# Will this change to a Trainium2 kernel pass its check?

The kernel runs 3 model parts in a row (whispe, codegen350, persimmon) on the 8 cores of one Trainium2 chip. It is written with Tile and Bass and kept as a source tree under src/, which a build step joins into one file. The check builds it, runs it in the instruction-level simulator with the race detector on, and compares the outputs with a reference. The source before the change passes.

## The change

~~~diff
--- a/src/codegen350/tables.py
+++ b/src/codegen350/tables.py
@@ -1,30 +1,28 @@
 from src.common.types import BF
 SEMS = ("tb_tp", "tb_ev", "tb_mm", "tb_out")
 def pe_turn(k):
-    k.pe.wait_ge(k.s["ln_ea"], 1)
-    k.pe.wait_ge(k.s["ln_eb"], 1)
     k.pe.wait_ge(k.s["c_ld2"], 16 * 5)
-    out = k.bank[2][:].bitcast(BF)
+    out = k.bank[6][:].bitcast(BF)
     for i, name in enumerate(("cos", "sin")):
         for m in range(4):
             at = 512 * i + 128 * m
             tp = k.pe.transpose(out[0:16, at:at + 128], k.t[name][:, m], k.t["ident"][:])
     tp.then_inc(k.s["tb_tp"], 1)
-def act_turned(k):
-    k.act.wait_ge(k.s["tb_tp"], 1)
-    k.act.wait_ge(k.s["c_pool"], 12)
-    src = k.bank[2][:].bitcast(BF)
-    for i, name in enumerate(("cosT", "sinT")):
-        out = k.t[name][0:16, :].rearrange("a (p m) -> a m p", m=4)
-        k.act.copy(out, src[0:16, 512 * i:512 * i + 512].rearrange("a (m p) -> a m p", m=4)).then_inc(k.s["tb_ev"], 1)
+def act_turned(k, i):
+    if i == 0:
+        k.act.wait_ge(k.s["tb_tp"], 1)
+        k.act.wait_ge(k.s["c_pool"], 12)
+    src = k.bank[6][0:16, 256 * i:256 * i + 256].bitcast(BF)
+    out = k.t[("cosT", "sinT")[i]][0:16, :].rearrange("a (p m) -> a m p", m=4)
+    k.act.copy(out, src.rearrange("a (m p) -> a m p", m=4)).then_inc(k.s["tb_ev"], 1)
 def pe_spread(k):
     spread = k.t["spread"][:].rearrange("p h x i e -> p (h x i e)")
     k.pe.wait_ge(k.s["c_pool"], 19)
     k.pe.wait_ge(k.s["tb_ev"], 2)
-    k.pe.matmul(k.bank[2][:], spread[0:17], k.t["cosT"][0:17, :], start=True, stop=True).then_inc(k.s["tb_mm"], 1)
-    k.pe.matmul(k.bank[3][:], spread[0:16], k.t["sinT"][0:16, :], start=True, stop=True).then_inc(k.s["tb_mm"], 1)
+    k.pe.matmul(k.bank[6][:], spread[0:17], k.t["cosT"][0:17, :], start=True, stop=True).then_inc(k.s["tb_mm"], 1)
+    k.pe.matmul(k.bank[7][:], spread[0:16], k.t["sinT"][0:16, :], start=True, stop=True).then_inc(k.s["tb_mm"], 1)
 def dve_tables(k):
     for i, name in enumerate(("ctab", "stab")):
         k.dve.wait_ge(k.s["tb_mm"], i + 1)
-        k.dve.tensor_copy(k.t[name][:], k.bank[2 + i][:]).then_inc(k.s["tb_out"], 1)
+        k.dve.tensor_copy(k.t[name][:], k.bank[6 + i][:]).then_inc(k.s["tb_out"], 1)
 
--- a/src/common/consts.py
+++ b/src/common/consts.py
@@ -2,7 +2,7 @@
 from src.common.types import ALU, AX
 NEG = -(2.0 ** 100)
 LOADED = (16 * 5, 16 * 10, 16 * 5)
-BANK = (6, 3, 0)
+BANK = (6, 4, 0)
 SEMS = ("c_pool", "c_ld0", "c_ld1", "c_ld2", "c_cols", "c_vec", "c_sel")
 IDENT, FILLED, SHAPED = 2, 12, 19
 def _row(k, queue, dst, name, sem):
--- a/src/main.py
+++ b/src/main.py
@@ -37,12 +37,12 @@
         with tc.tile_critical(name="first", done=done):
             first.emit(k, loads)
             done |= ends.first(k, places)
-        for g in (0, 1):
-            f1.store(k, g)
+        f1.store(k, 0)
         done = {}
         with tc.tile_critical(name="second", done=done):
             second.emit(k, loads)
             done |= ends.second(k)
+        f1.store(k, 1)
         for j in (0, 1):
             f2.store(k, j)
         done = {}
--- a/src/persimmon/plan.py
+++ b/src/persimmon/plan.py
@@ -3,7 +3,7 @@
 PLACES = {
     "own3": Place(B, (128, 8, 32), BF, "hand3", "mlp3"),
     "nall3": Place(B + KB, (128, 8, 8, 32), BF, "hand3", "mlp3"),
-    "hT3": Place(B + 5 * KB, (128, 16, 256), BF, "mlp3", "mlp3"),
+    "hT3": Place(A + 9 * KB, (128, 16, 256), BF, "hand3", "mlp3"),
     "rl0": Place(B + 13 * KB, (128, 256), F32, "mlp3", "mlp3"),
     "rl1": Place(B + 14 * KB, (128, 256), F32, "mlp3", "mlp3"),
     "hid3": Place(B + 15 * KB, (128, 8, 2, 128), BF, "mlp3", "mlp3"),
--- a/src/persimmon/up.py
+++ b/src/persimmon/up.py
@@ -1,6 +1,7 @@
 from src.common.plan import COL
 from src.common.types import ACT, ALU
 from src.persimmon.config import HIDDEN
+BANKS = (6, 7, 4, 5)
 SEMS = ("u3_gb", "u3_mm", "u3_rl", "u3_sq")
 REMOTE = ("r_e6a", "r_e6b")
 def dve_gain(k):
@@ -13,7 +14,13 @@
             out = k.t["hT3"][:, n].rearrange("p (m r i) -> p m r i", m=2, r=8)
             k.dve.tensor_scalar(out, src, vf[:, g + n:g + n + 1], vf[:, b + n:b + n + 1], ALU.mult, ALU.add).then_inc(k.s["u3_gb"], 1)
 def pe(k, tile):
-    out = k.bank[4 + tile % 4][:, 0:256]
+    out = k.bank[BANKS[tile % 4]][:, 0:256]
+    if tile == 0:
+        k.pe.wait_ge(k.s["y0_a"], 1)
+        k.pe.wait_ge(k.s["y0_b"], 1)
+    if tile == 2:
+        k.pe.wait_ge(k.s["y1_a"], 1)
+        k.pe.wait_ge(k.s["y1_b"], 1)
     if tile >= 4:
         k.pe.wait_ge(k.s["u3_sq"], tile - 3)
     for x in range(16):
@@ -27,10 +34,10 @@
     if tile >= 2:
         k.act.wait_ge(k.s["u3_sq"], tile - 1)
     k.act.wait_ge(k.s["u3_mm"], tile + 1)
-    k.act.activation(k.t[f"rl{tile % 2}"][:], k.bank[4 + tile % 4][:, 0:256], ACT.Relu, bias=k.t["vf"][:, b:b + 1]).then_inc(k.s["u3_rl"], 1)
+    k.act.activation(k.t[f"rl{tile % 2}"][:], k.bank[BANKS[tile % 4]][:, 0:256], ACT.Relu, bias=k.t["vf"][:, b:b + 1]).then_inc(k.s["u3_rl"], 1)
 def dve_square(k, tile):
     b = COL["persimmon_b_up"] + tile
     k.dve.wait_ge(k.s["u3_rl"], tile + 1)
     out = k.t["hid3"][:, tile].rearrange("p m t -> p (m t)")
-    k.dve.scalar_tensor_tensor(out, k.bank[4 + tile % 4][:, 0:256], k.t["vf"][:, b:b + 1], k.t[f"rl{tile % 2}"][:], ALU.add, ALU.mult).then_inc(k.s["u3_sq"], 1)
+    k.dve.scalar_tensor_tensor(out, k.bank[BANKS[tile % 4]][:, 0:256], k.t["vf"][:, b:b + 1], k.t[f"rl{tile % 2}"][:], ALU.add, ALU.mult).then_inc(k.s["u3_sq"], 1)
 
--- a/src/schedule/ends.py
+++ b/src/schedule/ends.py
@@ -1,6 +1,6 @@
 from src.common import arena
 SECOND = (
-    "hid2 wd2 wo2 mixT2 part0 part1 land20 land21 land22 land23 sel ones ident bd2 y0 y10 y11 half vf own3 nall3 hT3 hid3 "
+    "hid2 wd2 wo2 mixT2 part0 part1 land20 land21 land22 land23 sel ones ident bd2 y0 y10 y11 half vf x1h x1l land14 land15 bd1 own3 nall3 hT3 hid3 "
     "lm_st lm_mv lm_ve lm_rs lm_nb lm_n wu30 wu31 wu32 wu33 rl0 rl1 wd33"
 )
 THIRD = "hid3 wd30 wd31 wd32 wd33 part0 part1 part2 part3 land30 land31 land32 land33 ones bd3 ident y11 sel y20 y21 got20 got21"
@@ -13,20 +13,21 @@
     return {(k.s[f"p{i}"], v): [k.t[f"part{i}"][:]] for i, v in values.items()}
 def first(k, places):
     t = k.t
-    done = {(k.s["end1"], 4): _all(k, places, "start", "mlp2", but=("land20", "land21", "wd33")) + [k.d["y00"][:, :], k.d["y01"][:, :]]}
+    done = {(k.s["end1"], 4): _all(k, places, "start", "mlp2", but=("land20", "land21", "wd33", "y10", "y11", "hT3")) + [k.d["y00"][:, :]]}
     done |= {(k.s["w8"], 16): [t["wu30"][:]], (k.s["w9"], 16): [t["wu31"][:]], (k.s["w0"], 64): [t["wu32"][:]], (k.s["w1"], 32): [t["wu33"][:]]}
     done |= {(k.s["w2"], 32): [t["wd30"][:]], (k.s["w3"], 32): [t["wd31"][:]], (k.s["w4"], 32): [t["wd32"][:]], (k.s["w5"], 64): [t["wo2"][:]]}
     done |= _parts(k, {0: 32, 1: 32, 2: 32, 3: 32})
-    done |= {(k.s["sent"], 16 * 10): [t["y0"][:], t["own2"][:]]}
+    done |= {(k.s["sent"], 16 * 9): [t["y0"][:], t["own2"][:]]}
     done |= {(k.s["r_hello"], 16): [t["hello"][:]]}
-    done |= {(k.s["r_y00"], 16): [k.d["y00"][:, :]], (k.s["r_y01"], 16): [k.d["y01"][:, :]]}
+    done |= {(k.s["r_y00"], 16): [k.d["y00"][:, :]]}
     return done
 def second(k):
     t = k.t
-    done = {(k.s["end2"], 4): _listed(k, SECOND, range(8)) + [k.d["y10"][:, :], k.d["y11"][:, :]]}
+    done = {(k.s["end2"], 4): _listed(k, SECOND, range(8)) + [k.d[n][:, :] for n in ("y01", "y10", "y11")]}
     done |= {(k.s["w5"], 16): [t["wd33"][:]]}
     done |= _parts(k, {0: 16, 1: 16})
-    done |= {(k.s["sent"], 16 * 4): [t["y10"][:], t["y11"][:]]}
+    done |= {(k.s["sent"], 16 * 5): [t["y0"][:], t["y10"][:], t["y11"][:]]}
+    done |= {(k.s["r_y01"], 16): [k.d["y01"][:, :]]}
     done |= {(k.s["r_y10"], 16): [k.d["y10"][:, :]], (k.s["r_y11"], 16): [k.d["y11"][:, :]]}
     return done
 def third(k):
--- a/src/schedule/first.py
+++ b/src/schedule/first.py
@@ -50,8 +50,7 @@
     k.pool.wait_ge(k.s["r_e4b"], 16)
     for q in (4, 5):
         mlp.pool_part(k, q, f"e3{q}", f"land1{q}")
-    for g in (0, 1):
-        f1.pool_collect(k, g)
+    f1.pool_collect(k, 0)
     for q in (6, 7):
         mlp.pool_part(k, q, f"e5{m2.PIECES[q][0]}", f"land2{m2.PIECES[q][0]}")
 def dve(k):
@@ -72,8 +71,8 @@
     n1.lift(k, 5)
     consts.dve_sel(k)
     q1.dve_values(k, 1)
+    consts.dve_columns(k, 1)
     a1.dve(k)
-    consts.dve_columns(k, 1)
     u0, u1 = o1.NORM
     own.dve_stats(k, u0)
     own.dve_moments(k, u0)
@@ -86,11 +85,12 @@
     own.dve_lift(k, u1)
     o1.dve_low(k, 1)
     consts.dve_columns(k, 2)
-    tb.dve_tables(k)
     for g in (0, 1):
         mlp.dve_gain(k, m1.FFN[g])
     for q in range(4):
         mlp.dve_part(k, q, m1.BANKS[q][1])
+        if q == 2:
+            tb.dve_tables(k)
     q2.dve_pads(k)
     own.dve_stats(k, HAND2)
     own.dve_moments(k, HAND2)
@@ -102,7 +102,6 @@
     for n in (0, 1):
         q2.dve_products(k, n)
     q2.dve_values(k)
-    f1.dve_rows(k)
     a2.dve(k)
     for q in (6, 7):
         mlp.dve_part(k, q, m2.PIECES[q][1][1])
@@ -126,22 +125,24 @@
     own.act_keep(k, u1)
     own.act_scale(k, u1)
     own.act_lift(k, u1)
-    tb.act_turned(k)
     for tile in range(4):
         mlp.act_gelu(k, m1.FFN[0], tile)
     for q in range(4):
         mlp.act_part(k, q, m1.BANKS[q][0])
-    for tile in range(4):
+        if q < 2:
+            tb.act_turned(k, q)
+    for tile in (0, 1):
         mlp.act_gelu(k, m1.FFN[1], tile)
     own.act_keep(k, HAND2)
     own.act_scale(k, HAND2)
     own.act_lift(k, HAND2)
+    for tile in (2, 3):
+        mlp.act_gelu(k, m1.FFN[1], tile)
     for q in (4, 5):
         mlp.act_part(k, q, m1.BANKS[q][0])
+    q2.act_values(k)
     for n in (0, 1):
         q2.act_turned(k, n)
-    q2.act_values(k)
-    f1.act_rows(k)
     a2.act(k)
     for tile in range(4):
         mlp.act_gelu(k, m2.FFN, tile)
@@ -162,24 +163,25 @@
     n1.pe_turn(k, 5)
     q1.pe(k, 1)
     q1.pe_values(k, 1)
-    warm.pe(k, 6, 0)
+    k.pe.wait_ge(k.s["q1_vv"], 1)
+    consts.pe_columns(k, 1)
     a1.pe(k)
     k.pe.wait_ge(k.s["a1_mx"], 24)
-    consts.pe_columns(k, 1)
-    o1.pe(k, 0)
+    o1.pe_open(k, 0)
+    a1.pe_last(k, 4)
     o1.pe_open(k, 1)
+    a1.pe_last(k, 5)
+    for i in (0, 1):
+        o1.pe_half(k, 0, i)
     o1.pe_half(k, 1, 0)
-    k.pe.wait_ge(k.s["c_vec"], 3)
     own.pe_turn(k, o1.NORM[0])
     o1.pe_half(k, 1, 1)
+    k.pe.wait_ge(k.s["ln_lo"], 2)
+    consts.pe_columns(k, 2)
     k.pe.wait_ge(k.s["a1_mn"], 6)
     k.pe.wait_ge(k.s["a1_lf"], 6)
     own.pe_turn(k, o1.NORM[1])
-    tb.pe_turn(k)
-    k.pe.wait_ge(k.s["ln_lo"], 2)
-    consts.pe_columns(k, 2)
-    warm.pe(k, 4, 3)
-    tb.pe_spread(k)
+    warm.pe(k, 8, 3)
     big, small = m1.FFN
     k.pe.wait_ge(k.s["ln_lo"], 4)
     k.pe.wait_ge(k.s["ln_ea"], 2)
@@ -190,26 +192,33 @@
             mlp.pe_up(k, big, tile, half)
     k.pe.wait_ge(k.s["w4"], 16)
     k.pe.wait_ge(k.s["ge"], 4)
-    k.pe.wait_ge(k.s["tb_out"], 2)
     k.pe.wait_ge(k.s["c_vec"], 4)
     for q in range(4):
         if q >= 2:
             k.pe.wait_ge(k.s["da"], q - 1)
             k.pe.wait_ge(k.s["db"], q - 1)
         mlp.pe_down(k, big, q, m1.BANKS[q])
-    for tile in range(4):
+        if q == 0:
+            tb.pe_turn(k)
+        if q == 2:
+            tb.pe_spread(k)
+    k.pe.wait_ge(k.s["tb_out"], 2)
+    f1.pe_residual(k, 0)
+    for tile in (0, 1):
         mlp.pe_up(k, small, tile)
-    f1.pe_residual(k, 0)
     f1.pe_sum(k, 0)
+    for tile in (2, 3):
+        mlp.pe_up(k, small, tile)
     k.pe.wait_ge(k.s["da"], 4)
     k.pe.wait_ge(k.s["db"], 4)
+    own.pe_turn(k, HAND2)
     k.pe.wait_ge(k.s["ge"], 8)
     mlp.pe_down(k, small, 0, m1.BANKS[4])
-    own.pe_turn(k, HAND2)
+    warm.pe(k, 3, 4)
     k.pe.wait_ge(k.s["da"], 5)
     k.pe.wait_ge(k.s["db"], 5)
     mlp.pe_down(k, small, 1, m1.BANKS[5])
-    warm.pe(k, 10, 4)
+    warm.pe(k, 3, 4)
     k.pe.wait_ge(k.s["da"], 6)
     k.pe.wait_ge(k.s["db"], 6)
     k.pe.wait_ge(k.s["w5"], 64)
@@ -220,14 +229,10 @@
     for n in (0, 1):
         q2.pe_rotate(k, n)
     q2.pe_values(k)
+    mlp.pe_up(k, m2.FFN, 1)
+    a2.pe_first_scores(k)
     k.pe.wait_ge(k.s["ln_na"], 3)
     k.pe.wait_ge(k.s["ln_nc"], 3)
-    f1.pe_residual(k, 1)
-    f1.pe_sum(k, 1)
-    mlp.pe_up(k, m2.FFN, 1)
-    a2.pe_first_scores(k)
-    k.pe.wait_ge(k.s["y0_a"], 1)
-    k.pe.wait_ge(k.s["y0_b"], 1)
     mlp.pe_up(k, m2.FFN, 2)
     a2.pe_block(k, 0)
     mlp.pe_up(k, m2.FFN, 3)
--- a/src/schedule/second.py
+++ b/src/schedule/second.py
@@ -1,15 +1,17 @@
 from src.codegen350 import finish as f2
 from src.codegen350 import mlp as m2
-from src.common import mlp, stream
+from src.common import mlp, stream, warm
 from src.common import ownnorm as own
 from src.persimmon import up as u3
 from src.schedule.common import end
+from src.whispe import finish as f1
 def pool(k):
     for q in (8, 9):
         mlp.pool_part(k, q, f"e5{m2.PIECES[q][0]}", f"land2{m2.PIECES[q][0]}")
     own.pool_rstd(k, f2.HAND3)
     own.pool_gather_halves(k, f2.HAND3, "e6", "nall3")
     k.pool.wait_ge(k.s["r_e6b"], 16)
+    f1.pool_collect(k, 1)
     for j in (1, 0):
         f2.pool_collect(k, j)
 def dve(k):
@@ -19,8 +21,9 @@
     own.dve_moments(k, f2.HAND3)
     own.dve_scale(k, f2.HAND3)
     own.dve_lift(k, f2.HAND3)
+    f1.dve_rows(k)
+    f2.dve_rows(k)
     u3.dve_gain(k)
-    f2.dve_rows(k)
     for tile in range(8):
         u3.dve_square(k, tile)
 def act(k):
@@ -29,6 +32,7 @@
     own.act_keep(k, f2.HAND3)
     own.act_scale(k, f2.HAND3)
     own.act_lift(k, f2.HAND3)
+    f1.act_rows(k)
     f2.act_rows(k)
     for tile in range(8):
         u3.act_relu(k, tile)
@@ -37,13 +41,14 @@
         m2.pe_down(k, q)
     f2.pe_residual(k, 1)
     f2.pe_sum(k, 1)
-    own.pe_turn(k, f2.HAND3)
     k.pe.wait_ge(k.s["da"], 10)
     k.pe.wait_ge(k.s["db"], 10)
+    f1.pe_residual(k, 1)
+    f1.pe_sum(k, 1)
+    own.pe_turn(k, f2.HAND3)
     f2.pe_residual(k, 0)
     f2.pe_sum(k, 0)
-    k.pe.wait_ge(k.s["y1_a"], 1)
-    k.pe.wait_ge(k.s["y1_b"], 1)
+    warm.pe(k, 8, 3)
     for tile in range(8):
         u3.pe(k, tile)
 def emit(k, loads):
--- a/src/whispe/attention.py
+++ b/src/whispe/attention.py
@@ -1,4 +1,5 @@
 from src.common import softmax as sm
+from src.common import warm
 from src.whispe.config import Attn as C
 SEMS = sm.sems(C)
 def pe(k):
@@ -6,7 +7,10 @@
     k.pe.wait_ge(k.s["q1_vv"], 2)
     k.pe.wait_ge(k.s["q1_pad"], 5)
     sm.pe_scores(k, C, 0)
+    warm.pe(k, 8, 5)
     sm.pe_scores(k, C, 1)
+    warm.pe(k, 5, 5)
+    k.pe.wait_ge(k.s["c_vec"], 3)
     for b in (0, 1, 2):
         sm.pe_rows(k, C, b)
         if b < 2:
@@ -22,9 +26,9 @@
                 sm.pe_mix(k, C, 2 * b - 1)
         if b:
             sm.pe_turn(k, C, 2 * b - 1)
-    for n in (4, 5):
-        sm.pe_mix(k, C, n)
-        sm.pe_turn(k, C, n)
+def pe_last(k, n):
+    sm.pe_mix(k, C, n)
+    sm.pe_turn(k, C, n)
 def dve(k):
     for n in (0, 1, 2, 3):
         sm.dve_max(k, C, n)
--- a/src/whispe/plan.py
+++ b/src/whispe/plan.py
@@ -30,8 +30,8 @@
         "mixR10": Place(_b + 1536, (128, 8, 64), BF, "attn1", "out1"),
         "mixR11": Place(_b + 2560, (128, 8, 32), BF, "attn1", "out1"),
         "xo": Place(_b + 3 * KB, (96, 1024), BF, "start", "out1"),
-        "x1h": Place(_b + 5 * KB, (96, 1024), BF, "out1", "hand2"),
-        "x1l": Place(_b + 7 * KB, (96, 1024), BF, "out1", "hand2"),
+        "x1h": Place(_b + 5 * KB, (96, 1024), BF, "out1", "hand3"),
+        "x1l": Place(_b + 7 * KB, (96, 1024), BF, "out1", "hand3"),
         "ln_n": Place(_b + 9 * KB, (96, 1024), BF, "out1", "hand2"),
         "own10": Place(_b + 11 * KB, (128, 8, 64), BF, "out1", "mlp1"),
         "own11": Place(_b + 12 * KB, (128, 8, 32), BF, "out1", "mlp1"),
@@ -45,6 +45,6 @@
         "ln_rs": Place(_b + 31 * KB + 128, (96, 8), F32, "out1", "hand2"),
         "ln_nb": Place(_b + 31 * KB + 160, (96, 8), F32, "out1", "hand2"),
     }
-    | {f"land1{q}": Place(_b + 32 * KB + 2 * KB * q, (128, 1024), BF, "mlp1", "hand2") for q in range(6)}
+    | {f"land1{q}": Place(_b + 32 * KB + 2 * KB * q, (128, 1024), BF, "mlp1", "hand2" if q < 4 else "hand3") for q in range(6)}
 )
 
~~~

## Review

The change moves banks, semaphores, tile places and queue order across three stages of the kernel. The first question is how the unchanged src/schedule/first.py orders the engines, from its first line to line 80, on the pool and vector sides.

~~~text
$ cat -n src/schedule/first.py | sed -n '1,80p'
1	from src.codegen350 import attention as a2
2	from src.codegen350 import finish as f2
3	from src.codegen350 import mlp as m2
4	from src.codegen350 import qkv as q2
5	from src.codegen350 import tables as tb
6	from src.common import consts, exchange, mlp, stream, warm
7	from src.common import ownnorm as own
8	from src.common import softmax as sm
9	from src.schedule.common import HAND2, end
10	from src.whispe import attention as a1
11	from src.whispe import finish as f1
12	from src.whispe import fold
13	from src.whispe import mlp as m1
14	from src.whispe import norm_in as n1
15	from src.whispe import outproj as o1
16	from src.whispe import qkv as q1
17	def sp(k, loads):
18	    for m in (0, 1, 2, 3):
19	        n1.sp_tokens(k, m)
20	    stream.issue(k, loads, 0)
21	    for m in (4, 5):
22	        n1.sp_tokens(k, m)
23	    consts.sp_late(k)
24	    for n in (1, 2, 3, 4):
25	        stream.issue(k, loads, n)
26	    consts.sp_angles(k)
27	    o1.sp_own_rows(k)
28	    for n in range(5, 15):
29	        stream.issue(k, loads, n)
30	def pool(k):
31	    consts.pool_ident(k)
32	    consts.pool_fill(k)
33	    exchange.hello(k)
34	    for m in range(6):
35	        n1.pool_rstd(k, m)
36	    consts.pool_shape(k)
37	    for g in (0, 1):
38	        o1.pool_deal(k, g)
39	    for g in (0, 1):
40	        own.pool_rstd(k, o1.NORM[g])
41	        if g:
42	            k.pool.wait_ge(k.s["r_e20b"], 16)
43	            own.pool_gather(k, o1.NORM[1], "e21", "hall11")
44	        else:
45	            own.pool_gather_halves(k, o1.NORM[0], "e20", "hall10")
46	    for q in range(4):
47	        mlp.pool_part(k, q, f"e3{q}", f"land1{q}")
48	    own.pool_rstd(k, HAND2)
49	    own.pool_gather_halves(k, HAND2, "e4", "hall2")
50	    k.pool.wait_ge(k.s["r_e4b"], 16)
51	    for q in (4, 5):
52	        mlp.pool_part(k, q, f"e3{q}", f"land1{q}")
53	    for g in (0, 1):
54	        f1.pool_collect(k, g)
55	    for q in (6, 7):
56	        mlp.pool_part(k, q, f"e5{m2.PIECES[q][0]}", f"land2{m2.PIECES[q][0]}")
57	def dve(k):
58	    q1.dve_pads(k)
59	    n1.dve_moments(k, 0)
60	    n1.dve_moments(k, 1)
61	    n1.dve_scale(k, 0)
62	    n1.dve_moments(k, 2)
63	    consts.dve_columns(k, 0)
64	    n1.dve_moments(k, 3)
65	    n1.lift(k, 1)
66	    fold.dve(k)
67	    n1.lift(k, 3)
68	    n1.dve_moments(k, 4)
69	    n1.dve_moments(k, 5)
70	    n1.dve_scale(k, 5)
71	    q1.dve_values(k, 0)
72	    n1.lift(k, 5)
73	    consts.dve_sel(k)
74	    q1.dve_values(k, 1)
75	    a1.dve(k)
76	    consts.dve_columns(k, 1)
77	    u0, u1 = o1.NORM
78	    own.dve_stats(k, u0)
79	    own.dve_moments(k, u0)
80	    own.dve_scale(k, u0)
~~~

This read is to find how lines 81 to 160 of src/schedule/first.py order the rest of the vector engine, the activation engine and the start of the tensor engine before the change.

~~~text
$ cat -n src/schedule/first.py | sed -n '81,160p'
81	    own.dve_lift(k, u0)
82	    o1.dve_low(k, 0)
83	    own.dve_stats(k, u1)
84	    own.dve_moments(k, u1)
85	    own.dve_scale(k, u1)
86	    own.dve_lift(k, u1)
87	    o1.dve_low(k, 1)
88	    consts.dve_columns(k, 2)
89	    tb.dve_tables(k)
90	    for g in (0, 1):
91	        mlp.dve_gain(k, m1.FFN[g])
92	    for q in range(4):
93	        mlp.dve_part(k, q, m1.BANKS[q][1])
94	    q2.dve_pads(k)
95	    own.dve_stats(k, HAND2)
96	    own.dve_moments(k, HAND2)
97	    own.dve_scale(k, HAND2)
98	    own.dve_lift(k, HAND2)
99	    for q in (4, 5):
100	        mlp.dve_part(k, q, m1.BANKS[q][1])
101	    mlp.dve_gain(k, m2.FFN)
102	    for n in (0, 1):
103	        q2.dve_products(k, n)
104	    q2.dve_values(k)
105	    f1.dve_rows(k)
106	    a2.dve(k)
107	    for q in (6, 7):
108	        mlp.dve_part(k, q, m2.PIECES[q][1][1])
109	def act(k):
110	    consts.act_early(k)
111	    n1.act_scale(k, 1)
112	    n1.lift(k, 0)
113	    n1.act_scale(k, 2)
114	    n1.act_scale(k, 3)
115	    n1.lift(k, 2)
116	    fold.act(k)
117	    n1.act_scale(k, 4)
118	    q1.act_evacuate(k, 0)
119	    n1.lift(k, 4)
120	    q1.act_evacuate(k, 1)
121	    a1.act(k)
122	    u0, u1 = o1.NORM
123	    own.act_keep(k, u0)
124	    own.act_scale(k, u0)
125	    own.act_lift(k, u0)
126	    own.act_keep(k, u1)
127	    own.act_scale(k, u1)
128	    own.act_lift(k, u1)
129	    tb.act_turned(k)
130	    for tile in range(4):
131	        mlp.act_gelu(k, m1.FFN[0], tile)
132	    for q in range(4):
133	        mlp.act_part(k, q, m1.BANKS[q][0])
134	    for tile in range(4):
135	        mlp.act_gelu(k, m1.FFN[1], tile)
136	    own.act_keep(k, HAND2)
137	    own.act_scale(k, HAND2)
138	    own.act_lift(k, HAND2)
139	    for q in (4, 5):
140	        mlp.act_part(k, q, m1.BANKS[q][0])
141	    for n in (0, 1):
142	        q2.act_turned(k, n)
143	    q2.act_values(k)
144	    f1.act_rows(k)
145	    a2.act(k)
146	    for tile in range(4):
147	        mlp.act_gelu(k, m2.FFN, tile)
148	        sm.act_lift(k, a2.C, tile)
149	    for q in (6, 7):
150	        mlp.act_part(k, q, m2.PIECES[q][1][0])
151	def pe(k):
152	    k.pe.wait_ge(k.s["c_pool"], 12)
153	    n1.pe_turn(k, 0)
154	    consts.pe_columns(k, 0)
155	    for m in (1, 2, 3):
156	        n1.pe_turn(k, m)
157	    fold.pe(k)
158	    warm.pe(k, 2, 2)
159	    q1.pe(k, 0)
160	    n1.pe_turn(k, 4)
~~~

The vector and activation lists of src/schedule/first.py are known up to line 150. This read asks how src/common/mlp.py increments and waits on da, db, ge and the part semaphores, because the change interleaves other work between those pieces.

~~~text
$ cat -n src/common/mlp.py | sed -n '1,66p'
1	from typing import NamedTuple
2	from src.common.exchange import deal_rows
3	from src.common.types import ACT, ALU
4	SEMS = ("mg", "up", "ge", "dn", "da", "db")
5	class Ffn(NamedTuple):
6	    u: int
7	    tokens: int
8	    hall: str
9	    arrival: tuple
10	    gain: int
11	    bias: int
12	    wu: str
13	    b_up: int
14	    ubanks: tuple
15	    hid: str
16	    wd: str
17	def dve_gain(k, f):
18	    hall, vf = k.t[f.hall], k.t["vf"]
19	    k.dve.wait_ge(k.s["c_vec"], 3)
20	    for c in range(8):
21	        if c % 4 == 0:
22	            k.dve.wait_ge(k.s["r_" + f.arrival[c // 4]], 16)
23	        part = hall[:, :, c, :]
24	        g, b = vf[:, f.gain + c:f.gain + c + 1], vf[:, f.bias + c:f.bias + c + 1]
25	        k.dve.tensor_scalar(part, part, g, b, ALU.mult, ALU.add).then_inc(k.s["mg"], 1)
26	def pe_up(k, f, tile, half=None):
27	    bank, col = f.ubanks[tile]
28	    out = k.bank[bank][:, col:col + 8 * f.tokens].rearrange("p (r t) -> p r t", r=8)
29	    for c in range(8) if half is None else range(4 * half, 4 * half + 4):
30	        if tile == 0:
31	            k.pe.wait_ge(k.s["mg"], 8 * f.u + c + 1)
32	        mm = k.pe.matmul(out, k.t[f.wu][:, c, tile::4], k.t[f.hall][:, :, c, :], start=c == 0, stop=c == 7)
33	    if half != 0:
34	        mm.then_inc(k.s["up"], 1)
35	def act_gelu(k, f, tile):
36	    bank, col = f.ubanks[tile]
37	    k.act.wait_ge(k.s["c_vec"], 3)
38	    last = max(i for i in range(4) if f.ubanks[i][0] == bank)
39	    k.act.wait_ge(k.s["up"], 4 * f.u + last + 1)
40	    n = f.tokens // 16
41	    src = k.bank[bank][:, col:col + 8 * f.tokens].rearrange("p (r m i) -> p r m i", r=8, m=n)
42	    dst = k.t[f.hid][:, tile].rearrange("p m (r i) -> p r m i", r=8)
43	    k.act.activation(dst, src, ACT.Gelu_apprx_tanh, bias=k.t["vf"][:, f.b_up + tile:f.b_up + tile + 1]).then_inc(k.s["ge"], 1)
44	def pe_down(k, f, m, banks, extra=None):
45	    hid, wd = k.t[f.hid], k.t[f.wd]
46	    for half in (0, 1):
47	        cols, out = slice(512 * half, 512 * half + 512), k.bank[banks[half]][:]
48	        for i in range(4):
49	            mm = k.pe.matmul(out, hid[:, i, m], wd[:, i, cols], start=i == 0, stop=i == 3 and extra is None)
50	        if extra is not None:
51	            mm = k.pe.matmul(out, extra[0], extra[1][:, cols], start=False, stop=True)
52	        mm.then_inc(k.s["dn"], 1)
53	def act_part(k, q, bank):
54	    k.act.wait_ge(k.s["dn"], 2 * q + 1)
55	    if 4 <= q < 8:
56	        k.act.wait_ge(k.s[f"p{q % 4}"], 16)
57	    k.act.copy(k.t[f"part{q % 4}"][:, 0:512], k.bank[bank][:]).then_inc(k.s["da"], 1)
58	def dve_part(k, q, bank):
59	    k.dve.wait_ge(k.s["dn"], 2 * q + 2)
60	    if 4 <= q < 8:
61	        k.dve.wait_ge(k.s[f"p{q % 4}"], 16)
62	    k.dve.tensor_copy(k.t[f"part{q % 4}"][:, 512:1024], k.bank[bank][:]).then_inc(k.s["db"], 1)
63	def pool_part(k, q, name, land):
64	    k.pool.wait_ge(k.s["da"], q + 1)
65	    k.pool.wait_ge(k.s["db"], q + 1)
66	    deal_rows(k, name, k.t[land][:], k.t[f"part{q % 4}"][:], f"p{q % 4}")
~~~

The diff names out projection calls o1.pe, o1.pe_open and o1.pe_half. This read asks which banks and waits src/whispe/outproj.py uses in each, because the change calls pe_open and pe_half separately for group 0.

~~~text
$ cat -n src/whispe/outproj.py | sed -n '1,45p'
1	from concourse import bass
2	from src.common.exchange import deal
3	from src.common.ownnorm import Own
4	from src.common.types import ALU
5	from src.whispe.config import OWN, ROWS
6	SEMS = ("xo",)
7	REMOTE = ("r_e10", "r_e11")
8	NORM = tuple(Own(g, ROWS[g], (4 * g, 4 * g + 1), (4 * g + 2, 4 * g + 3), "x1h", f"own1{g}", "ln") for g in (0, 1))
9	def sp_own_rows(k):
10	    pid = k.sp.partition_id()
11	    for j in range(3):
12	        k.sp.dma_start(k.t["xo"][32 * j:32 * j + 32], k.ins["whispe_x"][bass.ds(pid * 32 + 256 * j, 32), :]).then_inc(k.s["xo"], 16)
13	def pool_deal(k, g):
14	    k.pool.wait_ge(k.s["a1_lf"], 6 if g else 4)
15	    deal(k, f"e1{g}", k.t[f"mixR1{g}"][:], k.t[f"mixT1{g}"][:])
16	def pe_open(k, g):
17	    r = slice(*ROWS[g])
18	    if g == 0:
19	        k.pe.wait_ge(k.s["xo"], 48)
20	    else:
21	        k.pe.wait_ge(k.s["a1_ex"], 18)
22	    for i in (0, 1):
23	        out, cols = k.bank[4 * g + i][r, :], slice(512 * i, 512 * i + 512)
24	        k.pe.matmul(out, k.t["ones"][0:1, 0:OWN[g]], k.t["bo"][:, cols], start=True, stop=False)
25	        k.pe.matmul(out, k.t["ident"][0:r.stop, r], k.t["xo"][0:r.stop, cols], start=False, stop=False)
26	def pe_half(k, g, i):
27	    r, cols = slice(*ROWS[g]), slice(512 * i, 512 * i + 512)
28	    if g == 0 and i == 0:
29	        k.pe.wait_ge(k.s["w1"], 16)
30	        k.pe.wait_ge(k.s["w2"], 16)
31	    if i == 0:
32	        k.pe.wait_ge(k.s[f"r_e1{g}"], 16)
33	    for c in range(8):
34	        mm = k.pe.matmul(k.bank[4 * g + i][r, :], k.t[f"mixR1{g}"][:, c], k.t[f"wo1{c // 4}"][:, c % 4, cols], start=False, stop=c == 7)
35	    mm.then_inc(k.s["ln_x"], 1)
36	def pe(k, g):
37	    pe_open(k, g)
38	    pe_half(k, g, 0)
39	    pe_half(k, g, 1)
40	def dve_low(k, g):
41	    r = slice(*ROWS[g])
42	    k.dve.wait_ge(k.s["ln_nc"], g + 1)
43	    for i in (0, 1):
44	        cols = slice(512 * i, 512 * i + 512)
45	        k.dve.tensor_tensor(k.t["x1l"][r, cols], k.bank[4 * g + i][r, :], k.t["x1h"][r, cols], ALU.subtract).then_inc(k.s["ln_lo"], 1)
~~~

The old src/schedule/second.py is only partly visible in the diff. This read asks how its engines are ordered over all 55 lines, to see what stands ahead of the moved f1 work there.

~~~text
$ cat -n src/schedule/second.py | sed -n '1,55p'
1	from src.codegen350 import finish as f2
2	from src.codegen350 import mlp as m2
3	from src.common import mlp, stream
4	from src.common import ownnorm as own
5	from src.persimmon import up as u3
6	from src.schedule.common import end
7	def pool(k):
8	    for q in (8, 9):
9	        mlp.pool_part(k, q, f"e5{m2.PIECES[q][0]}", f"land2{m2.PIECES[q][0]}")
10	    own.pool_rstd(k, f2.HAND3)
11	    own.pool_gather_halves(k, f2.HAND3, "e6", "nall3")
12	    k.pool.wait_ge(k.s["r_e6b"], 16)
13	    for j in (1, 0):
14	        f2.pool_collect(k, j)
15	def dve(k):
16	    for q in (8, 9):
17	        mlp.dve_part(k, q, m2.PIECES[q][1][1])
18	    own.dve_stats(k, f2.HAND3)
19	    own.dve_moments(k, f2.HAND3)
20	    own.dve_scale(k, f2.HAND3)
21	    own.dve_lift(k, f2.HAND3)
22	    u3.dve_gain(k)
23	    f2.dve_rows(k)
24	    for tile in range(8):
25	        u3.dve_square(k, tile)
26	def act(k):
27	    for q in (8, 9):
28	        mlp.act_part(k, q, m2.PIECES[q][1][0])
29	    own.act_keep(k, f2.HAND3)
30	    own.act_scale(k, f2.HAND3)
31	    own.act_lift(k, f2.HAND3)
32	    f2.act_rows(k)
33	    for tile in range(8):
34	        u3.act_relu(k, tile)
35	def pe(k):
36	    for q in (8, 9):
37	        m2.pe_down(k, q)
38	    f2.pe_residual(k, 1)
39	    f2.pe_sum(k, 1)
40	    own.pe_turn(k, f2.HAND3)
41	    k.pe.wait_ge(k.s["da"], 10)
42	    k.pe.wait_ge(k.s["db"], 10)
43	    f2.pe_residual(k, 0)
44	    f2.pe_sum(k, 0)
45	    k.pe.wait_ge(k.s["y1_a"], 1)
46	    k.pe.wait_ge(k.s["y1_b"], 1)
47	    for tile in range(8):
48	        u3.pe(k, tile)
49	def emit(k, loads):
50	    stream.issue(k, loads, 15)
51	    pool(k)
52	    act(k)
53	    dve(k)
54	    pe(k)
55	    end(k, "end2")
~~~

This read asks which banks and counts src/codegen350/finish.py uses for its groups, which share the second block with the moved f1 work after the change.

~~~text
$ cat -n src/codegen350/finish.py | sed -n '1,34p'
1	from src.common.exchange import collect
2	from src.common.ownnorm import Own
3	SEMS = ("y1_x", "y1_a", "y1_b")
4	REMOTE = ("r_y10", "r_y11")
5	HAND3 = Own(3, (0, 32), (0, 1), (2, 3), "y11", "own3", "lm")
6	BANKS = ((4, 5), (0, 1))
7	def pe_residual(k, j):
8	    for i in (0, 1):
9	        out, cols = k.bank[BANKS[j][i]][0:32, :], slice(512 * i, 512 * i + 512)
10	        k.pe.matmul(out, k.t["ones"][0:1, 0:32], k.t["bd2"][:, cols], start=True, stop=False)
11	        k.pe.matmul(out, k.t["ident"][0:64, 32 * j:32 * j + 32], k.t["y0"][0:64, cols], start=False, stop=False)
12	def pe_sum(k, j):
13	    for u in (0, 1):
14	        k.pe.wait_ge(k.s[f"r_e5{2 * j + u}"], 16)
15	        for i in (0, 1):
16	            sel = k.t["sel"][:, 80 - 16 * u:112 - 16 * u]
17	            mm = k.pe.matmul(k.bank[BANKS[j][i]][0:32, :], sel, k.t[f"land2{2 * j + u}"][:, 512 * i:512 * i + 512], start=False, stop=u == 1)
18	            if u:
19	                mm.then_inc(k.s["ln_x" if j else "y1_x"], 1)
20	def act_rows(k):
21	    k.act.wait_ge(k.s["y1_x"], 1)
22	    k.act.copy(k.t["y10"][:, 0:512], k.bank[BANKS[0][0]][0:32, :]).then_inc(k.s["y1_a"], 1)
23	def dve_rows(k):
24	    k.dve.wait_ge(k.s["y1_x"], 2)
25	    k.dve.tensor_copy(k.t["y10"][:, 512:1024], k.bank[BANKS[0][1]][0:32, :]).then_inc(k.s["y1_b"], 1)
26	def pool_collect(k, j):
27	    if j:
28	        k.pool.wait_ge(k.s["ln_hi"], 8)
29	    else:
30	        k.pool.wait_ge(k.s["y1_a"], 1)
31	        k.pool.wait_ge(k.s["y1_b"], 1)
32	    collect(k, f"y1{j}", k.d[f"y1{j}"][:, :], k.t[f"y1{j}"][:])
33	def store(k, j):
34	    k.sp.dma_start(k.outs[1][256 * j:256 * j + 256, :], k.d[f"y1{j}"][:, :])
~~~

This read asks which counts and banks src/common/ownnorm.py waits on, because own.pe_turn of HAND2 and of HAND3 change their places in the tensor order.

~~~text
$ cat -n src/common/ownnorm.py | sed -n '1,76p'
1	from typing import NamedTuple
2	from src.common.exchange import gather
3	from src.common.types import ACT, ALU, BF, EPS
4	SEMS = ("ln_x", "ln_st", "ln_ag", "ln_ve", "ln_pw", "ln_hi", "ln_nb", "ln_na", "ln_nc", "ln_tp", "ln_ea", "ln_eb", "ln_lo")
5	class Own(NamedTuple):
6	    u: int
7	    rows: tuple
8	    x: tuple
9	    turned: tuple
10	    keep: str
11	    own: str
12	    scratch: str
13	    @property
14	    def r(self):
15	        return slice(*self.rows)
16	def dve_stats(k, o):
17	    st = k.t[o.scratch + "_st"]
18	    k.dve.wait_ge(k.s["ln_x"], 2 * o.u + 1)
19	    k.dve.bn_stats(st[o.r, 0:6], k.bank[o.x[0]][o.r, :])
20	    k.dve.wait_ge(k.s["ln_x"], 2 * o.u + 2)
21	    k.dve.bn_stats(st[o.r, 6:12], k.bank[o.x[1]][o.r, :]).then_inc(k.s["ln_st"], 1)
22	def dve_moments(k, o):
23	    mv, ve = k.t[o.scratch + "_mv"], k.t[o.scratch + "_ve"]
24	    k.dve.wait_ge(k.s["ln_st"], o.u + 1)
25	    k.dve.bn_aggr(mv[o.r], k.t[o.scratch + "_st"][o.r]).then_inc(k.s["ln_ag"], 1)
26	    k.dve.wait_ge(k.s["ln_ag"], o.u + 1)
27	    k.dve.tensor_scalar_add(ve[o.r, 0:1], mv[o.r, 1:2], EPS).then_inc(k.s["ln_ve"], 1)
28	def pool_rstd(k, o):
29	    k.pool.wait_ge(k.s["ln_ve"], o.u + 1)
30	    rs, ve = k.t[o.scratch + "_rs"], k.t[o.scratch + "_ve"]
31	    k.pool.tensor_tensor(rs[o.r, 0:1], ve[o.r, 0:1], k.t["half"][o.r, 0:1], ALU.pow).then_inc(k.s["ln_pw"], 1)
32	def act_keep(k, o):
33	    k.act.wait_ge(k.s["ln_st"], o.u + 1)
34	    for i in (0, 1):
35	        k.act.copy(k.t[o.keep][o.r, 512 * i:512 * i + 512], k.bank[o.x[i]][o.r, :]).then_inc(k.s["ln_hi"], 1)
36	def dve_scale(k, o):
37	    mv, rs, nb = (k.t[o.scratch + x] for x in ("_mv", "_rs", "_nb"))
38	    k.dve.wait_ge(k.s["ln_pw"], o.u + 1)
39	    k.dve.tensor_scalar(nb[o.r, 0:1], mv[o.r, 0:1], rs[o.r, 0:1], -1.0, ALU.mult, ALU.mult).then_inc(k.s["ln_nb"], 1)
40	    k.dve.wait_ge(k.s["ln_hi"], 2 * o.u + 1)
41	    k.dve.tensor_scalar(k.t[o.scratch + "_n"][o.r, 0:512], k.bank[o.x[0]][o.r, :], mv[o.r, 0:1], rs[o.r, 0:1], ALU.subtract, ALU.mult).then_inc(k.s["ln_na"], 1)
42	def act_scale(k, o):
43	    if o.u:
44	        k.act.wait_ge(k.s["ln_tp"], 2 * o.u)
45	    k.act.wait_ge(k.s["ln_nb"], o.u + 1)
46	    rs, nb = k.t[o.scratch + "_rs"], k.t[o.scratch + "_nb"]
47	    k.act.activation(k.t[o.scratch + "_n"][o.r, 512:1024], k.bank[o.x[1]][o.r, :], ACT.Identity, bias=nb[o.r, 0:1], scale=rs[o.r, 0:1]).then_inc(k.s["ln_nc"], 1)
48	def pe_turn(k, o):
49	    k.pe.wait_ge(k.s["ln_na"], o.u + 1)
50	    k.pe.wait_ge(k.s["ln_nc"], o.u + 1)
51	    n, ng = k.t[o.scratch + "_n"], o.rows[1] - o.rows[0]
52	    for c in range(8):
53	        out = k.bank[o.turned[c // 4]][:].bitcast(BF)[:, ng * (c % 4):ng * (c % 4) + ng]
54	        tp = k.pe.transpose(out, n[o.r, c::8], k.t["ident"][o.r, o.r])
55	        if c % 4 == 3:
56	            tp.then_inc(k.s["ln_tp"], 1)
57	def act_lift(k, o):
58	    ng = o.rows[1] - o.rows[0]
59	    k.act.wait_ge(k.s["ln_tp"], 2 * o.u + 1)
60	    src = k.bank[o.turned[0]][:].bitcast(BF)[:, 0:4 * ng].rearrange("p (c t) -> p c t", c=4)
61	    k.act.copy(k.t[o.own][:, 0:4], src).then_inc(k.s["ln_ea"], 1)
62	def dve_lift(k, o):
63	    ng = o.rows[1] - o.rows[0]
64	    k.dve.wait_ge(k.s["ln_tp"], 2 * o.u + 2)
65	    src = k.bank[o.turned[1]][:].bitcast(BF)[:, 0:4 * ng].rearrange("p (c t) -> p c t", c=4)
66	    k.dve.tensor_copy(k.t[o.own][:, 4:8], src).then_inc(k.s["ln_eb"], 1)
67	def pool_gather(k, o, name, hall):
68	    k.pool.wait_ge(k.s["ln_ea"], o.u + 1)
69	    k.pool.wait_ge(k.s["ln_eb"], o.u + 1)
70	    gather(k, name, k.t[hall][:].rearrange("p r c t -> p r (c t)"), k.t[o.own][:].rearrange("p c t -> p (c t)"))
71	def pool_gather_halves(k, o, name, hall):
72	    n = 4 * (o.rows[1] - o.rows[0])
73	    dst, src = k.t[hall][:].rearrange("p r c t -> p r (c t)"), k.t[o.own][:].rearrange("p c t -> p (c t)")
74	    for half, lifted in enumerate(("ln_ea", "ln_eb")):
75	        k.pool.wait_ge(k.s[lifted], o.u + 1)
76	        gather(k, name + "ab"[half], dst[:, :, n * half:n * half + n], src[:, n * half:n * half + n])
~~~

Open hazards: bank 3 by warm.pe(k, 8, 3) against dve_lift of HAND3, and the banks of the tables. This grep asks what warm.pe waits on and writes.

~~~text
$ grep -rnE . src/common/warm.py
1:def pe(k, count, bank):
2:    rhs = k.t["ones"][:].unsqueeze(1).broadcast_to([128, 4, 128])
3:    for _ in range(count):
4:        k.pe.matmul(k.bank[bank][:].rearrange("p (a b) -> p a b", a=4), k.t["ident"][:], rhs, start=True, stop=True)
~~~

This grep asks for the bank numbers of HAND2 and the layers in the lines that define FFN, BANKS, PIECES, HAND2 and the attention banks.

~~~text
$ grep -rnE '^(BANKS|FFN|PIECES|HAND2|ROWS|OWN|QB|VB)|Ffn\(|^ +Ffn|[slmt]banks? *=|^ +[slmt]banks?:|^ +\(\(?[0-7], |[a-z]bank[s]? = |k\.bank\[[0-7]|bank\[[A-Z]' src
src/common/mlp.py:5:class Ffn(NamedTuple):
src/common/consts.py:31:            mm = k.pe.matmul(k.bank[BANK[step]][:, at + x:at + x + 1], row[:, j::cols], k.t["ones"][0:1, 0:1], start=True, stop=True)
src/common/consts.py:34:    bank = k.bank[BANK[step]]
src/whispe/config.py:6:OWN = (64, 32)
src/whispe/config.py:7:ROWS = ((0, 64), (64, 96))
src/whispe/config.py:23:    sbanks, lbanks, mbank, tbank = (0, 1, 2, 3), (4, 5), 6, 7
src/whispe/mlp.py:5:FFN = (
src/whispe/mlp.py:6:    Ffn(0, 64, "hall10", ("e20a", "e20b"), *_VEC, ((4, 0), (5, 0), (6, 0), (7, 0)), "hid10", "wd1"),
src/whispe/mlp.py:7:    Ffn(1, 32, "hall11", ("e21", "e21"), *_VEC, ((4, 0), (4, 256), (5, 0), (5, 256)), "hid11", "wd1"),
src/whispe/mlp.py:9:BANKS = ((0, 1), (2, 3), (0, 1), (2, 3), (0, 1), (0, 1))
src/whispe/fold.py:11:    w, bank = k.t["wqkv1"], k.bank[7]
src/whispe/fold.py:22:    vf, bank = k.t["vf"], k.bank[7]
src/whispe/outproj.py:23:        out, cols = k.bank[4 * g + i][r, :], slice(512 * i, 512 * i + 512)
src/whispe/outproj.py:34:        mm = k.pe.matmul(k.bank[4 * g + i][r, :], k.t[f"mixR1{g}"][:, c], k.t[f"wo1{c // 4}"][:, c % 4, cols], start=False, stop=c == 7)
src/whispe/outproj.py:45:        k.dve.tensor_tensor(k.t["x1l"][r, cols], k.bank[4 * g + i][r, :], k.t["x1h"][r, cols], ALU.subtract).then_inc(k.s["ln_lo"], 1)
src/whispe/finish.py:8:        out, cols = k.bank[6 + i][r, :], slice(512 * i, 512 * i + 512)
src/whispe/finish.py:18:            mm = k.pe.matmul(k.bank[6 + i][r, :], sel, k.t[f"land1{first + m}"][:, 512 * i:512 * i + 512], start=False, stop=m == n - 1)
src/whispe/finish.py:24:    k.act.copy(k.t["y0"][r, 0:512], k.bank[6][r, :]).then_inc(k.s["y0_a"], 1)
src/whispe/finish.py:28:    k.dve.tensor_copy(k.t["y0"][r, 512:1024], k.bank[7][r, :]).then_inc(k.s["y0_b"], 1)
src/whispe/qkv.py:18:            out = k.bank[2 + 3 * g + i][:, 0:128 * (b - a)]
src/whispe/qkv.py:26:        out = k.bank[4 + 3 * g][:, 128 * (m - a):128 * (m - a) + 128]
src/whispe/qkv.py:37:        bank = k.bank[2 + 3 * g + i]
src/whispe/qkv.py:44:    src = k.bank[4 + 3 * g][:, 0:128 * (b - a)].rearrange("p (t h e) -> p t h e", t=b - a, h=2)
src/persimmon/down.py:4:PIECES = {10: (0, 0, (0, 1)), 11: (1, 0, (2, 3)), 12: (0, 1, (0, 1)), 13: (1, 1, (2, 3))}
src/persimmon/up.py:16:    out = k.bank[4 + tile % 4][:, 0:256]
src/persimmon/up.py:30:    k.act.activation(k.t[f"rl{tile % 2}"][:], k.bank[4 + tile % 4][:, 0:256], ACT.Relu, bias=k.t["vf"][:, b:b + 1]).then_inc(k.s["u3_rl"], 1)
src/persimmon/up.py:35:    k.dve.scalar_tensor_tensor(out, k.bank[4 + tile % 4][:, 0:256], k.t["vf"][:, b:b + 1], k.t[f"rl{tile % 2}"][:], ALU.add, ALU.mult).then_inc(k.s["u3_sq"], 1)
src/persimmon/finish.py:8:        out, cols, half = k.bank[BANK][32 * n:32 * n + 32, :], slice(512 * n, 512 * n + 512), n % 2
src/persimmon/finish.py:18:            mm = k.pe.matmul(k.bank[BANK][32 * n:32 * n + 32, :], sel, k.t[f"land3{x}"][:, 512 * half:512 * half + 512], start=False, stop=m == 1)
src/persimmon/finish.py:23:    k.act.copy(k.t[f"y2{block}"][:], k.bank[BANK][r, :]).then_inc(k.s["y2_a"], 1)
src/schedule/common.py:21:HAND2 = ownnorm.Own(2, (0, 64), (6, 7), (2, 3), "y0", "own2", "ln")
src/codegen350/config.py:13:    sbanks, lbanks, mbank, tbank = (0, 1), (2, 3), 0, 1
src/codegen350/config.py:17:            ((0, 0, 0, 256, False), (1, 256, 0, 256, False)),
src/codegen350/config.py:18:            ((2, 512, 0, 256, True), (3, 768, 128, 128, True)),
src/codegen350/tables.py:7:    out = k.bank[2][:].bitcast(BF)
src/codegen350/tables.py:16:    src = k.bank[2][:].bitcast(BF)
src/codegen350/tables.py:24:    k.pe.matmul(k.bank[2][:], spread[0:17], k.t["cosT"][0:17, :], start=True, stop=True).then_inc(k.s["tb_mm"], 1)
src/codegen350/tables.py:25:    k.pe.matmul(k.bank[3][:], spread[0:16], k.t["sinT"][0:16, :], start=True, stop=True).then_inc(k.s["tb_mm"], 1)
src/codegen350/tables.py:29:        k.dve.tensor_copy(k.t[name][:], k.bank[2 + i][:]).then_inc(k.s["tb_out"], 1)
src/codegen350/mlp.py:5:FFN = Ffn(2, 64, "hall2", ("e4a", "e4b"), COL["codegen350_g_a"], COL["codegen350_b_a"], "wu2", COL["codegen350_b_up"],
(52 lines in all)
~~~

Lines 1 to 4 of src/common/warm.py show whole-bank writes and no wait. This read asks which banks and pieces src/codegen350/mlp.py gives q 6 to 9 and the up tiles.

~~~text
$ cat -n src/codegen350/mlp.py | sed -n '1,13p'
1	from src.common import mlp
2	from src.common.mlp import Ffn
3	from src.common.plan import COL
4	REMOTE = tuple(f"r_e5{m}" for m in range(4))
5	FFN = Ffn(2, 64, "hall2", ("e4a", "e4b"), COL["codegen350_g_a"], COL["codegen350_b_a"], "wu2", COL["codegen350_b_up"],
6	          ((4, 0), (5, 0), (6, 0), (7, 0)), "hid2", "wd2")
7	PIECES = {6: (2, (4, 5)), 7: (3, (6, 7)), 8: (0, (4, 5)), 9: (1, (6, 7))}
8	def pe_down(k, q):
9	    m, banks = PIECES[q]
10	    if q >= 8:
11	        k.pe.wait_ge(k.s["da"], q - 1)
12	        k.pe.wait_ge(k.s["db"], q - 1)
13	    mlp.pe_down(k, FFN, m, banks, extra=(k.t["mixT2"][:, m], k.t["wo2"]))
~~~

The lines of src/common/mlp.py and src/codegen350/finish.py call deal_rows and collect by name. This read asks which counters src/common/exchange.py raises at the sender and at the receiver.

~~~text
$ cat -n src/common/exchange.py | sed -n '1,12p'
1	ALL_LANDED = 16
2	def hello(k):
3	    k.pool.wait_ge(k.s["c_pool"], 4)
4	    gather(k, "hello", k.t["hello"][:], k.t["ones"][:, 0:16])
5	def gather(k, name, dst, src, local="sent"):
6	    k.pool.remote_dma_broadcast_einops(dst, src, remote_sem=k.s["r_" + name], local_sem=k.s[local], repeat="R p f -> S p R f")
7	def deal(k, name, dst, src):
8	    k.pool.remote_dma_broadcast_einops(dst, src, remote_sem=k.s["r_" + name], local_sem=k.s["sent"], rearrange="R p S t -> S p R t")
9	def deal_rows(k, name, dst, src, local):
10	    k.pool.remote_dma_broadcast_einops(dst, src, remote_sem=k.s["r_" + name], local_sem=k.s[local], rearrange="R (S i) d -> S (R i) d")
11	def collect(k, name, dst, src):
12	    k.pool.remote_dma_broadcast_einops(dst, src, remote_sem=k.s["r_" + name], local_sem=k.s["sent"], repeat="R t d -> S (R t) d")
~~~

Lines 40 to 47 of the unchanged second block order own.pe_turn of HAND3 before f2.pe_sum of group 0, and lines 62 to 66 of src/common/ownnorm.py read bank 3 in dve_lift. This grep asks for each wait on ln_eb, to see whether the tensor engine waits for that read.

~~~text
$ grep -rnE 'ln_eb|ln_ea|y1_b"|y0_b"|u3_gb' src
src/common/ownnorm.py:4:SEMS = ("ln_x", "ln_st", "ln_ag", "ln_ve", "ln_pw", "ln_hi", "ln_nb", "ln_na", "ln_nc", "ln_tp", "ln_ea", "ln_eb", "ln_lo")
src/common/ownnorm.py:61:    k.act.copy(k.t[o.own][:, 0:4], src).then_inc(k.s["ln_ea"], 1)
src/common/ownnorm.py:66:    k.dve.tensor_copy(k.t[o.own][:, 4:8], src).then_inc(k.s["ln_eb"], 1)
src/common/ownnorm.py:68:    k.pool.wait_ge(k.s["ln_ea"], o.u + 1)
src/common/ownnorm.py:69:    k.pool.wait_ge(k.s["ln_eb"], o.u + 1)
src/common/ownnorm.py:74:    for half, lifted in enumerate(("ln_ea", "ln_eb")):
src/whispe/finish.py:3:SEMS = ("y0_x", "y0_a", "y0_b")
src/whispe/finish.py:28:    k.dve.tensor_copy(k.t["y0"][r, 512:1024], k.bank[7][r, :]).then_inc(k.s["y0_b"], 1)
src/whispe/finish.py:34:        k.pool.wait_ge(k.s["y0_b"], 1)
src/persimmon/config.py:12:    (_DOWN[3:4], "hand3", "mlp3", (("dn", 20), ("u3_gb", 1))),
src/persimmon/up.py:4:SEMS = ("u3_gb", "u3_mm", "u3_rl", "u3_sq")
src/persimmon/up.py:14:            k.dve.tensor_scalar(out, src, vf[:, g + n:g + n + 1], vf[:, b + n:b + n + 1], ALU.mult, ALU.add).then_inc(k.s["u3_gb"], 1)
src/persimmon/up.py:22:            k.pe.wait_ge(k.s["u3_gb"], x + 1)
src/schedule/first.py:185:    k.pe.wait_ge(k.s["ln_ea"], 2)
src/schedule/first.py:186:    k.pe.wait_ge(k.s["ln_eb"], 2)
src/schedule/first.py:230:    k.pe.wait_ge(k.s["y0_b"], 1)
src/schedule/second.py:46:    k.pe.wait_ge(k.s["y1_b"], 1)
src/codegen350/tables.py:4:    k.pe.wait_ge(k.s["ln_ea"], 1)
src/codegen350/tables.py:5:    k.pe.wait_ge(k.s["ln_eb"], 1)
src/codegen350/finish.py:3:SEMS = ("y1_x", "y1_a", "y1_b")
src/codegen350/finish.py:25:    k.dve.tensor_copy(k.t["y10"][:, 512:1024], k.bank[BANKS[0][1]][0:32, :]).then_inc(k.s["y1_b"], 1)
src/codegen350/finish.py:31:        k.pool.wait_ge(k.s["y1_b"], 1)
~~~

The waits on ln_eb are src/common/ownnorm.py 69 and, through the loop printed at line 74, 75 on the pool, src/schedule/first.py 186 and the old src/codegen350/tables.py 5 on the tensor engine, so nothing on the tensor engine in src/schedule/second.py waits for it. src/codegen350/mlp.py line 7 gives q 8 and 9 to land20 and land21. The question is whether the check reports bank 3.

## Verdict

1. The change adds warm.pe(k, 8, 3) to src/schedule/second.py after f2.pe_sum(k, 0) and moves the y1_a and y1_b waits into u3.pe, tile 2. warm.py line 4 overwrites all of bank 3 and has no wait.
2. HAND3 is turned into banks 2 and 3 (codegen350/finish.py 5); dve_lift reads bank 3 (ownnorm.py 65-66) and raises ln_eb. Before, no tensor write of bank 3 stood between that turn and the wait for y1_b, which dve_rows raises after dve_lift.
3. Now between pe_turn(HAND3) and the warm matmuls stand f2.pe_residual(0), without waits, and f2.pe_sum(0), waiting on r_e50 and r_e51. Pool parts 8 and 9 send those before pool_rstd and wait only for da and db; neither follows dve_lift. The da 10 and db 10 waits stand earlier. This should fire.
4. First-block warm on bank 3: ln_lo 2 follows dve_lift on the vector engine; closed. The table bank 6 is covered by ge 4 and tb_ev 2, and tb_out 2 precedes f1.pe_residual; closed.
5. The y0 and y1 waits guard the u3 banks; closed.
6. Stream slots were not read; open, but weigh little. Step 3 decides: data race.

Forecast: data race.

## The check

~~~text
tile_stack_whispe_codegen350_persimmon.py: 39 modules, 1662 lines
E   concourse.bass_interp.WorkerRaceCondition: Worker process crashed during simulation: 1 (exit code 1), 2 (exit code 1), 3 (exit code 1), 4 (exit code 1), 5 (exit code 1), 7 (exit code 1), 8 (exit code 1)
E   Worker 1 raised bass_rust.PsumBankConflict: PSUM bank conflict (core 0): PE WRITE(bank3) and the earlier DVE READ(bank3) both use PSUM bank 3, partitions 0-31, and nothing orders them: the earlier instruction is DVE instruction #179 and engine PE is only synchronized with DVE instructions through #178. Two engines may not access one 2048-byte PSUM bank within the same 32-partition quadrant at the same time, reads included and whether or not their bytes overlap (here partitions 0-127 on DVE and 0-127 on PE): the bank is one single-ported RAM per partition and the hardware does not arbitrate. On trn2 the NEFF runs to completion and NRT reports TRAINIUM_NC_ERROR_TYPE_PSUM_COLLISION (NRT_EXEC_COMPLETED_WITH_ERR, code 1004), a colliding read can return corrupted data and a colliding Activation or DVE write is mostly dropped; measured for every pairing of a PE write, an Activation read or write and a DVE read or write in one block, clean across quadrants and across banks. Order the two with a semaphore wait, or put them on different banks. (neuron-cc's scheduler fences such pairs, in a
E   Prior Instruction I-2040 : DVE TensorCopy wait:S[ln_tp]>=8 out=[dt.bfloat16@timed_kernel/own3_229_set+128:[[256, 128], [1, 128]]] in=[dt.bfloat16@bank3_set:[[1024, 128], [1, 128]]]  update:S[ln_eb]++1 layer=timed_kernel
E   Current Instruction I-2147 :  PE Matmult out=[dt.float32@bank3_set:[[512, 128], [1, 512]]] in=[dt.bfloat16@timed_kernel/ones_95_set:[[128, 128], [0, 4], [1, 128]], dt.bfloat16@timed_kernel/ident_94_set:[[128, 128], [1, 128]]] start_tensor_calc=True stop_tensor_calc=True tile_size=(128, 128) tile_position=(0, 0)  layer=timed_kernel
E   Prior READ AP: PhysicalAccessPattern(ap=[[1024, 128], [1, 128]], offset=0, dtype=dt.bfloat16, dynamic_ap_info=None, memref='bank3', memsetref='bank3_set', shape_register=None, bass_ap=None)
E   Current WRITE AP: PhysicalAccessPattern(ap=[[512, 128], [1, 512]], offset=0, dtype=dt.float32, dynamic_ap_info=None, memref='bank3', memsetref='bank3_set', shape_register=None, bass_ap=None)
E   Prior Instruction Traceback:
E     File "test_sim_stack_whispe_codegen350_persimmon.py", line 1161, in test_tile_stack_whispe_codegen350_persimmon
E       _rtest()
E     File "test_sim_stack_whispe_codegen350_persimmon.py", line 867, in test_tile_stack_whispe_codegen350_persimmon
E       _ret = tile_stack_whispe_codegen350_persimmon_kernel(tc, ins, outs)
E     File "src/main.py:43, in tile_stack_whispe_codegen350_persimmon_kernel
E       schedule_second__emit(k, loads)
E     File "src/schedule/second.py:58, in schedule_second__emit
E       schedule_second__dve(k)
E     File "src/schedule/second.py:23, in schedule_second__dve
E       common_ownnorm__dve_lift(k, codegen350_finish__HAND3)
E     File "src/common/ownnorm.py:66, in common_ownnorm__dve_lift
E       k.dve.tensor_copy(k.t[o.own][:, 4:8], src).then_inc(k.s["ln_eb"], 1)
E   Current Instruction Traceback:
E     File "test_sim_stack_whispe_codegen350_persimmon.py", line 1161, in test_tile_stack_whispe_codegen350_persimmon
E       _rtest()
E     File "test_sim_stack_whispe_codegen350_persimmon.py", line 867, in test_tile_stack_whispe_codegen350_persimmon
E       _ret = tile_stack_whispe_codegen350_persimmon_kernel(tc, ins, outs)
E     File "src/main.py:43, in tile_stack_whispe_codegen350_persimmon_kernel
E       schedule_second__emit(k, loads)
E     File "src/schedule/second.py:59, in schedule_second__emit
E       schedule_second__pe(k)
E     File "src/schedule/second.py:51, in schedule_second__pe
E       common_warm__pe(k, 8, 3)
E     File "src/common/warm.py:4, in common_warm__pe
E       k.pe.matmul(k.bank[bank][:].rearrange("p (a b) -> p a b", a=4), k.t["ident"][:], rhs, start=True, stop=True)
E   (The other workers' errors are in this exception's `raised`, and on stderr.)
1 failed
~~~

## Finding the cause

The check reported bank 3: the warm matmul of src/schedule/second.py line 51 against the dve_lift read at src/common/ownnorm.py line 66, with the tensor engine synchronized one vector instruction too early. This grep asks whether check.log reports a different pair as well.

~~~text
$ grep -rnE 'PSUM bank conflict|Race|Deadlock|Uninit|raised' check.log
393:E   concourse.bass_interp.WorkerRaceCondition: Worker process crashed during simulation: 1 (exit code 1), 2 (exit code 1), 3 (exit code 1), 4 (exit code 1), 5 (exit code 1), 7 (exit code 1), 8 (exit code 1)
394:E   Worker 1 raised bass_rust.PsumBankConflict: PSUM bank conflict (core 0): PE WRITE(bank3) and the earlier DVE READ(bank3) both use PSUM bank 3, partitions 0-31, and nothing orders them: the earlier instruction is DVE instruction #179 and engine PE is only synchronized with DVE instructions through #178. Two engi
430:E   (The other workers' errors are in this exception's `raised`, and on stderr.)
~~~

The change is now in src, and the message gave line 51 of src/schedule/second.py for the warm matmuls. This read asks for the exact lines of the tensor engine there and what it has waited for ahead of line 51.

~~~text
$ cat -n src/schedule/second.py | sed -n '17,60p'
17	def dve(k):
18	    for q in (8, 9):
19	        mlp.dve_part(k, q, m2.PIECES[q][1][1])
20	    own.dve_stats(k, f2.HAND3)
21	    own.dve_moments(k, f2.HAND3)
22	    own.dve_scale(k, f2.HAND3)
23	    own.dve_lift(k, f2.HAND3)
24	    f1.dve_rows(k)
25	    f2.dve_rows(k)
26	    u3.dve_gain(k)
27	    for tile in range(8):
28	        u3.dve_square(k, tile)
29	def act(k):
30	    for q in (8, 9):
31	        mlp.act_part(k, q, m2.PIECES[q][1][0])
32	    own.act_keep(k, f2.HAND3)
33	    own.act_scale(k, f2.HAND3)
34	    own.act_lift(k, f2.HAND3)
35	    f1.act_rows(k)
36	    f2.act_rows(k)
37	    for tile in range(8):
38	        u3.act_relu(k, tile)
39	def pe(k):
40	    for q in (8, 9):
41	        m2.pe_down(k, q)
42	    f2.pe_residual(k, 1)
43	    f2.pe_sum(k, 1)
44	    k.pe.wait_ge(k.s["da"], 10)
45	    k.pe.wait_ge(k.s["db"], 10)
46	    f1.pe_residual(k, 1)
47	    f1.pe_sum(k, 1)
48	    own.pe_turn(k, f2.HAND3)
49	    f2.pe_residual(k, 0)
50	    f2.pe_sum(k, 0)
51	    warm.pe(k, 8, 3)
52	    for tile in range(8):
53	        u3.pe(k, tile)
54	def emit(k, loads):
55	    stream.issue(k, loads, 15)
56	    pool(k)
57	    act(k)
58	    dve(k)
59	    pe(k)
60	    end(k, "end2")
~~~

The bank 0 reads of HAND3 lie in src/common/ownnorm.py lines 19, 35 and 41, which pe_turn follows through ln_na and ln_nc. This read of the changed src/persimmon/up.py asks whether the third layer touches bank 0 or 3 after the warm matmuls, and what it waits for.

~~~text
$ cat -n src/persimmon/up.py | sed -n '1,43p'
1	from src.common.plan import COL
2	from src.common.types import ACT, ALU
3	from src.persimmon.config import HIDDEN
4	BANKS = (6, 7, 4, 5)
5	SEMS = ("u3_gb", "u3_mm", "u3_rl", "u3_sq")
6	REMOTE = ("r_e6a", "r_e6b")
7	def dve_gain(k):
8	    vf, g, b = k.t["vf"], COL["persimmon_g_m"], COL["persimmon_b_m"]
9	    for c in range(8):
10	        if c % 4 == 0:
11	            k.dve.wait_ge(k.s["r_e6" + "ab"[c // 4]], 16)
12	        src = k.t["nall3"][:, :, c, :].rearrange("p r (m i) -> p m r i", m=2)
13	        for n in (c, 8 + c):
14	            out = k.t["hT3"][:, n].rearrange("p (m r i) -> p m r i", m=2, r=8)
15	            k.dve.tensor_scalar(out, src, vf[:, g + n:g + n + 1], vf[:, b + n:b + n + 1], ALU.mult, ALU.add).then_inc(k.s["u3_gb"], 1)
16	def pe(k, tile):
17	    out = k.bank[BANKS[tile % 4]][:, 0:256]
18	    if tile == 0:
19	        k.pe.wait_ge(k.s["y0_a"], 1)
20	        k.pe.wait_ge(k.s["y0_b"], 1)
21	    if tile == 2:
22	        k.pe.wait_ge(k.s["y1_a"], 1)
23	        k.pe.wait_ge(k.s["y1_b"], 1)
24	    if tile >= 4:
25	        k.pe.wait_ge(k.s["u3_sq"], tile - 3)
26	    for x in range(16):
27	        n = 8 * (x % 2) + x // 2
28	        if tile == 0:
29	            k.pe.wait_ge(k.s["u3_gb"], x + 1)
30	        mm = k.pe.matmul(out, k.t[f"wu3{n // 4}"][:, n % 4, tile::HIDDEN], k.t["hT3"][:, n], start=x == 0, stop=x == 15)
31	    mm.then_inc(k.s["u3_mm"], 1)
32	def act_relu(k, tile):
33	    b = COL["persimmon_b_up"] + tile
34	    if tile >= 2:
35	        k.act.wait_ge(k.s["u3_sq"], tile - 1)
36	    k.act.wait_ge(k.s["u3_mm"], tile + 1)
37	    k.act.activation(k.t[f"rl{tile % 2}"][:], k.bank[BANKS[tile % 4]][:, 0:256], ACT.Relu, bias=k.t["vf"][:, b:b + 1]).then_inc(k.s["u3_rl"], 1)
38	def dve_square(k, tile):
39	    b = COL["persimmon_b_up"] + tile
40	    k.dve.wait_ge(k.s["u3_rl"], tile + 1)
41	    out = k.t["hid3"][:, tile].rearrange("p m t -> p (m t)")
42	    k.dve.scalar_tensor_tensor(out, k.bank[BANKS[tile % 4]][:, 0:256], k.t["vf"][:, b:b + 1], k.t[f"rl{tile % 2}"][:], ALU.add, ALU.mult).then_inc(k.s["u3_sq"], 1)
~~~

check.log prints one conflict, worker 1's, on the bank 3 pair, and src/persimmon/up.py uses banks 6, 7, 4 and 5, not 0 or 3. This grep asks which waits the last load of the second block has, since the u3_gb wait at line 12 of src/persimmon/config.py now follows f1.dve_rows and f2.dve_rows.

~~~text
$ grep -rnE . src/persimmon/config.py
1:T, OWN, HIDDEN = 256, 32, 8
2:_UP = tuple((f"wu3{n}", slice(None), "persimmon_w_up", "(s p k) n -> s p k n", dict(s=2, p=128), (n // 2, slice(None), slice(4 * (n % 2), 4 * (n % 2) + 4)), (128, 4, 1024)) for n in range(4))
3:_DOWN = tuple((f"wd3{n}", slice(None), "persimmon_w_down", "(p f) n -> p f n", dict(p=128), (slice(None), slice(2 * n, 2 * n + 2)), (128, 2, 2048)) for n in range(4))
4:LOADS = (
5:    (_UP[0:1], "start", "mlp3", (("mg", 8),)),
6:    (_UP[1:2], "start", "mlp3", (("mg", 8),)),
7:    (_UP[2:3], "attn1", "mlp3", (("q1_wf", 8), ("q1_fb", 3), ("mg", 8))),
8:    (_UP[3:4], "mlp1", "mlp3", (("ln_x", 4), ("q2_mm", 3))),
9:    (_DOWN[0:1], "mlp1", "mlp3", (("ln_x", 4), ("q2_mm", 3))),
10:    (_DOWN[1:2], "qkv2", "mlp3", (("up", 8),)),
11:    (_DOWN[2:3], "qkv2", "mlp3", (("dn", 12),)),
12:    (_DOWN[3:4], "hand3", "mlp3", (("dn", 20), ("u3_gb", 1))),
13:)
~~~

The grep of src/persimmon/config.py shows the load table; how a load turns its waits into instructions is not known yet. This grep asks how src/common/stream.py issues a load and places its slot, to see whether the later u3_gb bears on bank 3.

~~~text
$ grep -rnE . src/common/stream.py
1:from typing import NamedTuple
2:from src.common.arena import SLOT, SLOTS, WEIGHTS, Place
3:from src.common.types import BF
4:class Load(NamedTuple):
5:    parts: tuple
6:    first: str
7:    last: str
8:    credit: tuple = ()
9:def places(loads):
10:    out = {}
11:    for n, load in enumerate(loads):
12:        at = WEIGHTS + SLOT * (n % SLOTS)
13:        for name, *_, shape in load.parts:
14:            if name not in out:
15:                out[name] = Place(at, shape, BF, load.first, load.last)
16:                at += out[name].bytes
17:        assert at <= WEIGHTS + SLOT * (n % SLOTS + 1), n
18:    return out
19:def issue(k, loads, n):
20:    load = loads[n]
21:    for name, value in load.credit:
22:        k.sp.wait_ge(k.s[name], value)
23:    for name, to, source, pattern, sizes, cut, _ in load.parts:
24:        view = k.ins[source].rearrange(pattern, **sizes)
25:        k.sp.dma_start(k.t[name][to], view[cut]).then_inc(k.s[f"w{n % SLOTS}"], 16)
~~~

The load table shows wd33 waiting for dn 20 and u3_gb 1 on the sync queue, and src/common/stream.py lines 21 to 25 put those waits ahead of that load's transfers, so neither bears on bank 3. The question for this run is whether warm matmuls on bank 0, whose HAND3 reads precede ln_na 4 and ln_nc 4 on their engines, clear the conflict.

The message names a tensor-engine write of bank 3 by warm.pe(k, 8, 3), src/schedule/second.py line 51, against the vector-engine read of bank 3 in dve_lift of HAND3, src/common/ownnorm.py line 66, which nothing orders. The turned half in bank 3 is released by ln_eb 4, and the tensor engine does not wait for it between pe_turn at line 48 and line 51: residual has no wait, and pe_sum(0) waits only for r_e50 and r_e51, sent before the norm. The added warm line set it off. Bank 0 is free there: dve_stats, act_keep and dve_scale read it, and pe_turn waits for ln_na 4 and ln_nc 4, which follow those reads on their engines.

~~~diff
--- a/src/schedule/second.py
+++ b/src/schedule/second.py
@@ -48,7 +48,7 @@
     own.pe_turn(k, f2.HAND3)
     f2.pe_residual(k, 0)
     f2.pe_sum(k, 0)
-    warm.pe(k, 8, 3)
+    warm.pe(k, 8, 0)
     for tile in range(8):
         u3.pe(k, tile)
 def emit(k, loads):
~~~

The check will likely pass: the warm matmuls now write bank 0, whose HAND3 readers have finished by ln_na 4 and ln_nc 4, and they keep their place without a further wait. The stores and the moved group 1 work should come out as the reference has them.

~~~text
tile_stack_whispe_codegen350_persimmon.py: 39 modules, 1662 lines
Relative error of output 0 in the simulator: 3.503e-03
Relative error of output 1 in the simulator: 4.930e-03
Relative error of output 2 in the simulator: 5.715e-03
1 passed
~~~

## Why

In src/schedule/second.py the change put warm.pe(k, 8, 3) after own.pe_turn(k, f2.HAND3), which writes banks 2 and 3. dve_lift in src/common/ownnorm.py reads bank 3 and then raises ln_eb, but the tensor engine reached the warm matmuls without waiting for that count or a later one of the vector engine. The check named this pair, a PE write and a DVE read of bank 3, as PsumBankConflict. Changing only the warm bank from 3 to 0 passed; the HAND3 reads of bank 0 precede ln_na 4 and ln_nc 4, awaited in pe_turn.

Warm matmuls on bank 3 held in the first block, behind ln_lo 2, which follows dve_lift of NORM[0], and failed in the second, where no count awaited before them followed dve_lift of HAND3.

Read before the verdict: src/schedule/first.py:1-80, src/schedule/first.py:81-160, src/common/mlp.py:1-66, src/whispe/outproj.py:1-45, src/schedule/second.py:1-55, src/codegen350/finish.py:1-34, src/common/ownnorm.py:1-76, src/codegen350/mlp.py:1-13, src/common/exchange.py:1-12.
